# Will this change to a Trainium2 kernel pass its check?

The kernel runs 3 model parts in a row (vith, minicpm2, bitnet) on the 8 cores of one Trainium2 chip. It is written with Tile and Bass and kept as a source tree under src/, which a build step joins into one file. The check builds it, runs it in the instruction-level simulator with the race detector on, and compares the outputs with a reference. The source before the change passes.

## The change

~~~diff
--- a/src/bitnet/ffn.py
+++ b/src/bitnet/ffn.py
@@ -45,7 +45,7 @@
     accumulate(k.nc, acc, pairs)
     k.nc.vector.tensor_add(k.buf("b_y2")[:], acc, k.buf("b_x1")[:])
 def output(k, out):
-    every = box(k, "B0", CORES, Q_OWN)[: c.T]
+    every = box(k, "A1", CORES, Q_OWN)[: c.T]
     k.nc.scalar.copy(every[:, 0, :], k.buf("b_y2")[:])
     root.send(k, [(lambda rank: every[:, rank, :], k.buf("b_y2")[:])], own=False)
     k.nc.sync.dma_start(out=out[:, :], in_=every.rearrange("p r n -> p (r n)"))
--- a/src/bitnet/norm_in.py
+++ b/src/bitnet/norm_in.py
@@ -5,20 +5,13 @@
 from src.common.dims import CORES, OWN, P
 from src.common.exchange import box, scales, scatter, tiles
 from src.common.groups import A
-from src.common.residual import add_scaled
 from src.minicpm2 import ffn
 from src.minicpm2.config import C as M
 def run(k):
-    h, x1 = k.buf("b_h")[:], k.buf("m_x1A")[:]
-    acc = down.folded(k, ffn.arrived(k, A))
-    add_scaled(k, h, acc[:, :, :OWN], M.Y_SCALE, x1[:, :, :OWN])
+    h = k.buf("m_yA")[:]
+    down.add_folded(k, ffn.arrived(k, A), h, M.Y_SCALE, k.buf("m_x1A")[:])
     begun = k.wire.begin(tiles(box(k, "A0", CORES, n, OWN), h))
-    sq = norms.square(k, h)
-    add_scaled(k, k.buf("m_yA")[:], acc, M.Y_SCALE, x1)
-    yield
-    r = norms.inverse_rms(k, sq, [m % n for m in range(c.TILES)], c.EPS)
-    yield
-    k.wire.finish(begun, scales(k, "A", norms.turn(k, r)))
+    yield from norms.follow(k, begun, "A", norms.square(k, h), [m % n for m in range(c.TILES)], c.EPS)
 def send_rows(k):
     rows, d = k.buf("m_rowsA")[:OWN, :], n * P
     k.nc.gpsimd.tensor_copy(rows[:, d:], rows[:, : c.D - d])
--- a/src/bitnet/out_proj.py
+++ b/src/bitnet/out_proj.py
@@ -20,10 +20,10 @@
     sq = k.scratch((c.T, Q_OWN), F32, "row32", 3)
     nc.scalar.activation(sq[:], x1[:], ACT.Square, accum_out=k.buf("b_ssq")[:])
 def send(k):
-    begun = k.wire.begin(gather(box(k, "B1", CORES, Q_OWN)[: c.T], k.buf("b_x1h")[:], "R p n -> S p R n"))
+    begun = k.wire.begin(gather(box(k, "A1", CORES, Q_OWN)[: c.T], k.buf("b_x1h")[:], "R p n -> S p R n"))
     k.wire.finish(begun, sums(k, norms.turn(k, k.buf("b_ssq")[:])))
 def turn(k):
-    nc, rows, cols, step = k.nc, box(k, "B1", c.D)[: c.T, :], k.buf("b_h2T"), c.TILES // 4
+    nc, rows, cols, step = k.nc, box(k, "A1", c.D)[: c.T, :], k.buf("b_h2T"), c.TILES // 4
     for n, a in enumerate(range(0, c.TILES, step)):
         ps = k.bank("sc", (P, step, c.T), BF16)
         for i in range(step):
--- a/src/bitnet/plan.py
+++ b/src/bitnet/plan.py
@@ -16,23 +16,22 @@
     Load("b_wu", "bitnet_w_up", "(p k) n -> p k n"),
 ]
 def plan(a):
-    a.buf("b_kn", (P, PAIRS // 4, 4, c.HD), BF16, "v_qkv", "m_ffnB")
-    a.buf("b_kT", (P, PAIRS, PAST), BF16, "v_out", "b_attn")
-    a.buf("b_vn", (PAST, PAIRS, c.HD), BF16, "m_qkvB", "b_attn")
-    a.buf("b_wqkv", (P, c.TILES, Q_OWN + 2 * KV_OWN), BF16, "m_qkvA", "b_qkv")
-    a.buf("b_wo", (P, c.TILES, Q_OWN), BF16, "m_ffnA", "b_out")
-    a.buf("b_wg", (P, c.TILES, FF_OWN), BF16, "m_ffnA1", "b_ffn")
-    a.buf("b_wu", (P, c.TILES, FF_OWN), BF16, "b_attn", "b_ffn")
-    a.buf("b_wd", (c.FF_P, CORES, c.FF_TILES, Q_OWN), BF16, "b_out", "end")
+    a.buf("b_kn", (P, PAIRS // 4, 4, c.HD), BF16, "v_qkv", "v_ffnB")
+    a.buf("b_kT", (P, PAIRS, PAST), BF16, "v_ffnB", "b_attn")
+    a.buf("b_vn", (PAST, PAIRS, c.HD), BF16, "m_ffnA", "b_attn")
+    a.buf("b_wqkv", (P, c.TILES, Q_OWN + 2 * KV_OWN), BF16, "m_ffnA", "m_qkvB")
+    a.buf("b_wo", (P, c.TILES, Q_OWN), BF16, "b_attn", "b_out")
+    a.buf("b_wg", (P, c.TILES, FF_OWN), BF16, "b_attn", "b_ffn")
+    a.buf("b_wu", (P, c.TILES, FF_OWN), BF16, "b_out", "b_ffn")
+    a.buf("b_wd", (c.FF_P, CORES, c.FF_TILES, Q_OWN), BF16, "b_out", "b_ffn")
     a.buf("b_rope", (P, P), BF16, "start", "b_attn")
     a.buf("b_gm", (c.T, Q_OWN), BF16, "start", "b_out")
     a.buf("b_rms", (P, c.T), F32, "b_out", "b_ffn")
     a.buf("b_rms_diag", (c.T, c.T), F32, "b_out", "b_ffn")
-    a.buf("b_cs_row", (2, P), BF16, "start", "v_attn")
-    a.buf("b_cs", (P, 2), F32, "start", "v_attn")
-    a.buf("b_h", (P, IN_TILES, OWN), BF16, "m_ffnB", "b_qkv")
-    a.buf("b_hT", (P, IN_TILES, c.T), BF16, "m_ffnB", "b_qkv")
-    a.buf("b_qkv", (c.T, Q_OWN + 2 * KV_OWN), BF16, "m_ffnB", "b_attn")
+    a.buf("b_cs_row", (2, P), BF16, "start", "v_qkv")
+    a.buf("b_cs", (P, 2), F32, "start", "v_qkv")
+    a.buf("b_hT", (P, IN_TILES, c.T), BF16, "m_qkvB", "m_qkvB")
+    a.buf("b_qkv", (c.T, Q_OWN + 2 * KV_OWN), BF16, "m_qkvB", "b_attn")
     a.buf("b_cols", (P, c.HEADS + 2 * KV, SEQ), BF16, "b_attn", "b_attn")
     a.buf("b_turned", (P, c.HEADS + KV, SEQ), BF16, "b_attn", "b_attn")
     a.buf("b_mix", (P, c.HEADS, SEQ), BF16, "b_attn", "b_out")
@@ -40,9 +39,9 @@
     a.buf("b_x1", (c.T, Q_OWN), F32, "b_out", "end")
     a.buf("b_x1h", (c.T, Q_OWN), BF16, "b_out", "b_ffn")
     a.buf("b_ssq", (c.T, 1), F32, "b_out", "b_ffn")
-    a.buf("b_h2T", (P, c.TILES, c.T), BF16, "b_out", "b_ffn")
-    a.buf("b_hid", (c.FF_P, c.FF_TILES, c.T), BF16, "b_ffn", "end")
-    a.buf("b_y2", (c.T, Q_OWN), BF16, "end", "end")
+    a.buf("b_h2T", (P, c.TILES, c.T), BF16, "b_ffn", "b_ffn")
+    a.buf("b_hid", (c.FF_P, c.FF_TILES, c.T), BF16, "b_ffn", "m_ffnB")
+    a.buf("b_y2", (c.T, Q_OWN), BF16, "b_ffn", "end")
 def load_down(k, stream):
     tile, full = k.buf("b_wd"), c.FF_P * (c.FF_TILES - 1)
     rows = k.ins["bitnet_w_down"].rearrange("(r l) n -> r l n", r=CORES)
--- a/src/common/arena.py
+++ b/src/common/arena.py
@@ -1,7 +1,7 @@
 import random
 from dataclasses import dataclass
 from src.common.dims import P, size
-LIMIT = 184 * 1024
+LIMIT = 178.5 * 1024
 GRAIN = 64
 ORDERS = 600
 @dataclass
--- a/src/common/down.py
+++ b/src/common/down.py
@@ -1,5 +1,6 @@
 from src.common.dims import BANK_F32, BF16, CORES, P
 from src.common.matmul import accumulate, accumulate_last, fold
+from src.common.residual import add_scaled
 def plan(arena, cfg, g, first, last):
     arena.buf(f"{cfg.name}_hid{g.name}", (cfg.FF_P, cfg.FF_TILES - 1, g.tokens), BF16, first, last)
     arena.buf(f"{cfg.name}_last{g.name}", (cfg.FF_P, g.tokens), BF16, first, last)
@@ -30,9 +31,15 @@
     moving = [hidden(k, cfg, g, f) for f in range(cfg.FF_TILES)]
     buffers = [k.buf(f"{cfg.name}_{n}{g.name}") for n in ("hid", "last")]
     yield from partial(k, "down", moving, w, (*buffers, w_tile, part), part[:])
-def folded(k, recv):
-    tiles, mine = recv.shape[2], recv.shape[3]
-    acc = k.bank("ac", (P, tiles, mine))
+def folded(k, recv, tiles=slice(None)):
+    recv = recv[:, :, tiles, :]
+    acc = k.bank("ac", (P, recv.shape[2], recv.shape[3]))
     fold(k.nc, acc.rearrange("p m t -> p (m t)"), k.buf("ident")[:], [recv[:, r, :, :].rearrange("p m t -> p (m t)") for r in range(CORES)])
     return acc
+def add_folded(k, recv, out, scale, x):
+    n, step = recv.shape[2], min(recv.shape[2], BANK_F32 // recv.shape[3])
+    step = n // -(-n // step)
+    for a in range(0, n, step):
+        here = slice(a, min(n, a + step))
+        add_scaled(k, out[:, here, :], folded(k, recv, here), scale, x[:, here, :])
 
--- a/src/common/exchange.py
+++ b/src/common/exchange.py
@@ -3,12 +3,12 @@
 BOXES = {
     "A0": (P, 3072),
     "A1": (P, 3840),
-    "B0": (P, 3072),
-    "B1": (P, 3072),
+    "B0": (P, 4608),
+    "B1": (P, 4608),
     "X": (P, 320),
 }
 SCALES = {"A": 0, "B": 32}
-FLOATS = {"scales": (64, 256), "sums": (8, 96)}
+FLOATS = {"scales": (64, 384), "sums": (8, 96)}
 def plan(arena, first, last):
     for name, (p, cols) in BOXES.items():
         arena.buf(f"box_{name}", (p, cols), BF16, first, last)
--- a/src/common/groups.py
+++ b/src/common/groups.py
@@ -17,7 +17,8 @@
     @property
     def range(self):
         return range(self.first, self.first + self.chunks)
-A, B = Group("A", 0, 2), Group("B", 2, 2)
+HALVES = (Group("L", 0, 2), Group("H", 2, 2))
+A, B = Group("A", 0, 1), Group("B", 1, 3)
 GROUPS = (A, B)
 def group_of(t):
     return next(g for g in GROUPS if t in g.range)
--- a/src/minicpm2/ffn.py
+++ b/src/minicpm2/ffn.py
@@ -14,8 +14,7 @@
         if f == 0:
             r = norms.rows_of(k, g)
             nc.vector.scalar_tensor_tensor(both[:], r, 0.5, r, ALU.mult, ALU.mult)
-        pair = k.scratch((P, 2, g.tokens), F32, "row32", 3)
-        t, s = pair[: c.FF_P, 0, :], pair[: c.FF_P, 1, :]
+        t, s = (k.scratch((P, g.tokens), F32, tag, bufs)[: c.FF_P, :] for tag, bufs in (("row32", 3), ("p", 3)))
         nc.vector.tensor_mul(t, gate, r[: c.FF_P, :])
         nc.scalar.activation(t, t, ACT.Tanh, scale=0.5)
         nc.vector.tensor_mul(s, gate, both[: c.FF_P, :])
@@ -26,9 +25,9 @@
         yield
 def run(k, g):
     yield from up(k, g)
-    yield from down.project(k, c, g, k.buf("m_wdown"), k.buf("m_wdown"), k.buf("m_part"))
+    yield from down.project(k, c, g, k.buf("m_wdown"), k.buf("m_wdown"), k.buf(f"m_part{g.name}"))
 def send(k, g):
-    scatter_tiles(k, arrived(k, g), k.buf("m_part")[:])
+    scatter_tiles(k, arrived(k, g), k.buf(f"m_part{g.name}")[:])
 def arrived(k, g):
-    return box(k, "A1", CORES, c.TILES, g.mine)
+    return box(k, f"{g.name}1", CORES, c.TILES, g.mine)
 
--- a/src/minicpm2/handover.py
+++ b/src/minicpm2/handover.py
@@ -1,10 +1,8 @@
 from src.common import down, output, transpose
-from src.common.residual import add_scaled
 from src.minicpm2 import ffn
 from src.minicpm2.config import C as c
 def finish(k, g):
-    acc = down.folded(k, ffn.arrived(k, g))
-    add_scaled(k, k.buf(f"m_y{g.name}")[:], acc, c.Y_SCALE, k.buf(f"m_x1{g.name}")[:])
+    down.add_folded(k, ffn.arrived(k, g), k.buf(f"m_y{g.name}")[:], c.Y_SCALE, k.buf(f"m_x1{g.name}")[:])
 def turn_rows(k, g):
     yield from transpose.to_rows(k, k.buf(f"m_rows{g.name}"), k.buf(f"m_y{g.name}"))
 def send_rows(k, g):
--- a/src/minicpm2/out_proj.py
+++ b/src/minicpm2/out_proj.py
@@ -1,12 +1,11 @@
 from src.common import down, norms, vectors
 from src.common.dims import BF16, CORES, OWN, P
 from src.common.exchange import box, scatter_tiles, tiles
-from src.common.residual import add_scaled
 from src.minicpm2.config import C as c
 from src.minicpm2.config import MIX_P, MIX_TILES
 def project(k, g, t):
     n = MIX_TILES
-    mix, mixT, w, part = (k.buf(x) for x in (f"m_mix{g.name}", f"m_mixT{t % 2}", "m_wo", "m_part"))
+    mix, mixT, w, part = (k.buf(x) for x in (f"m_mix{g.name}", f"m_mixT{t % 2}", "m_wo", f"m_part{g.name}"))
     ps = k.bank("tr", (MIX_P, n, P), BF16)
     for i in range(n):
         k.nc.tensor.transpose(ps[:, i, :], mix[:, t - g.first, i * MIX_P : (i + 1) * MIX_P], k.buf("ident")[:])
@@ -17,8 +16,7 @@
     if t == g.range[-1]:
         scatter_tiles(k, box(k, f"{g.name}1", CORES, c.TILES, g.mine), part[:])
 def finish(k, g):
-    acc = down.folded(k, box(k, f"{g.name}1", CORES, c.TILES, g.mine))
-    add_scaled(k, k.buf(f"m_x1{g.name}")[:], acc, c.Y_SCALE, k.buf(f"m_x{g.name}")[:])
+    down.add_folded(k, box(k, f"{g.name}1", CORES, c.TILES, g.mine), k.buf(f"m_x1{g.name}")[:], c.Y_SCALE, k.buf(f"m_x{g.name}")[:])
 def normalize(k, g):
     x1, h2 = k.buf(f"m_x1{g.name}")[:], k.buf(f"m_h2{g.name}")[:]
     k.nc.vector.tensor_mul(h2, x1, norms.over_tokens(vectors.cols(k, "minicpm2_g_m"), g.mine))
--- a/src/minicpm2/plan.py
+++ b/src/minicpm2/plan.py
@@ -15,33 +15,32 @@
 ]
 OUT_LOADS = [Load("m_wo", "minicpm2_w_o", p=MIX_P)]
 DOWN_LOADS = [Load("m_wdown", "minicpm2_w_down", p=c.FF_P)]
-PHASES = {"A": ("v_ffnB", "m_qkvA", "m_qkvB", "m_ffnA", "m_ffnB"), "B": ("m_qkvA", "m_qkvB", "m_ffnA", "b_attn", "b_out")}
+PHASES = {"A": ("v_ffnB", "v_ffnB", "m_ffnA", "m_ffnA", "m_qkvB"), "B": ("m_ffnA", "m_qkvB", "b_out", "m_ffnB", "end")}
 def plan(a):
-    a.buf("m_cs_rows", (P, 2, CHUNKS, TURNED), BF16, "start", "v_attn")
+    a.buf("m_cs_rows", (P, 2, CHUNKS, TURNED), BF16, "start", "v_qkv")
     a.buf("m_cs", (P, 2, 2, c.T), BF16, "start", "m_qkvB")
     a.buf("m_perm", (P, P), BF16, "start", "m_qkvB")
-    a.buf("m_sign", (P, 3), F32, "start", "v_attn")
+    a.buf("m_sign", (P, 3), F32, "start", "v_qkv")
     a.buf("m_wqkv", (P, c.TILES, Q + 2 * K), BF16, "v_qkv", "m_qkvB")
-    a.buf("m_wo", (MIX_P, MIX_TILES, c.D), BF16, "v_qkv", "m_ffnA2")
+    a.buf("m_wo", (MIX_P, MIX_TILES, c.D), BF16, "v_qkv", "b_attn")
     for i in range(2):
-        a.buf(f"m_mixT{i}", (MIX_P, MIX_TILES, P), BF16, "m_qkvA", "m_ffnA2")
-    a.buf("m_wgu", (P, 2, c.TILES, c.FF_TILES * c.FF_P), BF16, "v_out", "b_out")
-    a.buf("m_wdown", (c.FF_P, c.FF_TILES, c.D), BF16, "v_ffnA", "b_out")
-    a.buf("m_qA", (P, c.T), BF16, "m_qkvA", "m_qkvB")
-    a.buf("m_qB", (c.HD, c.T), BF16, "m_qkvA", "m_qkvB")
-    a.buf("m_kk", (P, c.T), BF16, "m_qkvA", "m_qkvB")
-    a.buf("m_v", (P, CHUNKS, c.HD), BF16, "m_qkvA", "m_qkvB")
-    a.buf("m_part", (P, CORES, c.TILES, GROUPS[0].mine), BF16, "m_qkvA", "b_out")
+        a.buf(f"m_mixT{i}", (MIX_P, MIX_TILES, P), BF16, "v_ffnB", "b_attn")
+    a.buf("m_wgu", (P, 2, c.TILES, c.FF_TILES * c.FF_P), BF16, "v_out", "m_ffnB")
+    a.buf("m_wdown", (c.FF_P, c.FF_TILES, c.D), BF16, "v_ffnA", "m_ffnB")
+    a.buf("m_qA", (P, c.T), BF16, "v_ffnB", "m_qkvB")
+    a.buf("m_qB", (c.HD, c.T), BF16, "v_ffnB", "m_qkvB")
+    a.buf("m_kk", (P, c.T), BF16, "v_ffnB", "m_qkvB")
+    a.buf("m_v", (P, CHUNKS, c.HD), BF16, "v_ffnB", "m_qkvB")
     for g in GROUPS:
         n, (arrive, attn, out, ffn, leave) = g.mine, PHASES[g.name]
-        a.buf(f"m_x{g.name}", (P, c.TILES, n), BF16, arrive, "m_ffnA2")
-        a.buf(f"m_h{g.name}", (P, c.TILES, n), BF16, arrive, attn)
+        a.buf(f"m_part{g.name}", (P, CORES, c.TILES, n), BF16, attn, leave)
+        a.buf(f"m_x{g.name}", (P, c.TILES, n), BF16, arrive, "b_out")
         a.buf(f"m_mix{g.name}", (P, g.chunks, c.COLS), BF16, attn, out)
         a.buf(f"m_x1{g.name}", (P, c.TILES, n), F32, out, leave)
         a.buf(f"m_h2{g.name}", (P, c.TILES, n), BF16, out, ffn)
-        down.plan(a, c, g, *{"A": ("m_ffnA", "m_ffnA2"), "B": ("m_ffnA2", "b_out")}[g.name])
-        a.buf(f"m_y{g.name}", (P, c.TILES, n), BF16, leave, "b_ffn")
-        a.buf(f"m_rows{g.name}", (n, c.D + (1024 if g is GROUPS[0] else 0)), BF16, leave, "b_ffn")
+        down.plan(a, c, g, {"A": "m_ffnA", "B": "b_out"}[g.name], ffn)
+        a.buf(f"m_y{g.name}", (P, c.TILES, n), BF16, leave, "end")
+        a.buf(f"m_rows{g.name}", (n, c.D + (1024 if g is GROUPS[0] else 0)), BF16, leave, "end")
 def load_hidden(k, stream):
     tile = k.buf("m_wgu")
     copies = [(tile[:, i], k.ins[n].rearrange("(k p) n -> p k n", p=P)) for i, n in enumerate(("minicpm2_w_gate", "minicpm2_w_up"))]
--- a/src/minicpm2/qkv.py
+++ b/src/minicpm2/qkv.py
@@ -16,14 +16,14 @@
     return in_order(box(k, f"{g.name}0", CORES, n, g.mine), m % n, g)
 def heads(k, g):
     nc, w, kk = k.nc, k.buf("m_wqkv"), k.buf("m_kk")
-    acc = k.bank("mm", (P, 2, g.tokens))
+    raw = k.scratch((P, 2, g.tokens), BF16, "pT", 2)
     for i in (1, 0):
-        accumulate(nc, acc[:, i, :], [(w[:, m, i * P : (i + 1) * P], rows_in(k, g, m)) for m in range(c.TILES)])
+        acc = k.bank("mm", (P, g.tokens))
+        accumulate(nc, acc, [(w[:, m, i * P : (i + 1) * P], rows_in(k, g, m)) for m in range(c.TILES)])
         if i:
             r = norms.rows_of(k, g, ordered=True)
+        nc.vector.tensor_mul(raw[:, i, :], acc, r)
         yield
-    raw = k.scratch((P, 2, g.tokens), BF16, "pT", 2)
-    nc.vector.tensor_mul(raw[:], acc, norms.over_tiles(r, 2))
     yield from values(k, g, r)
     lo, hi, every = slice(0, c.HD), slice(c.HD, P), slice(0, P)
     outs = [(1, hi, kk[hi, g.cols]), (1, lo, k.buf("m_qB")[:, g.cols]), (0, every, k.buf("m_qA")[:, g.cols])]
--- a/src/minicpm2/rope.py
+++ b/src/minicpm2/rope.py
@@ -28,14 +28,14 @@
         yield
 def turn(k, raw, g, outs):
     nc, cs = k.nc, k.buf("m_cs")
-    other = k.bank("mm", (P, 2, g.tokens))
-    for i in range(2):
-        nc.tensor.matmul(other[:, i, :], lhsT=k.buf("m_perm")[:], rhs=raw[:, i, :], start=True, stop=True)
-    a = k.scratch((P, 2, g.tokens), F32, "row32", 3)
-    nc.vector.tensor_mul(a[:], raw, cs[:, :, 0, g.cols])
-    yield
-    b = k.scratch((P, 2, g.tokens), F32, "row32", 3)
-    nc.vector.tensor_mul(b[:], other, cs[:, :, 1, g.cols])
-    for i, rows, out in outs:
-        nc.vector.tensor_add(out, a[rows, i, :], b[rows, i, :])
+    for i in (1, 0):
+        other = k.bank("mm", (P, g.tokens))
+        nc.tensor.matmul(other, lhsT=k.buf("m_perm")[:], rhs=raw[:, i, :], start=True, stop=True)
+        a, b = (k.scratch((P, g.tokens), F32, "row32", 3) for _ in range(2))
+        nc.vector.tensor_mul(a[:], raw[:, i, :], cs[:, i, 0, g.cols])
+        nc.vector.tensor_mul(b[:], other, cs[:, i, 1, g.cols])
+        for tile, rows, out in outs:
+            if tile == i:
+                nc.vector.tensor_add(out, a[rows, :], b[rows, :])
+        yield
 
--- a/src/schedule.py
+++ b/src/schedule.py
@@ -6,9 +6,9 @@
 from src.bitnet import plan as b_plan
 from src.bitnet import qkv as b_qkv
 from src.bitnet import rope as b_rope
-from src.common import consts, down, vectors
+from src.common import consts, vectors
 from src.common.exchange import Wire
-from src.common.groups import A, B
+from src.common.groups import HALVES, A, B
 from src.common.matmul import keep_warm
 from src.common.order import gpsimd_behind
 from src.common.pipeline import Pipeline
@@ -32,8 +32,7 @@
 from src.vith import qkv as v_qkv
 from src.vith.config import C as V
 PHASES = [
-    "start", "v_qkv", "v_attn", "v_out", "v_ffnA", "v_ffnB",
-    "m_qkvA", "m_qkvB", "m_ffnA", "m_ffnA1", "m_ffnA2", "m_ffnB", "m_ffnB2", "b_qkv", "b_attn", "b_out", "b_ffn", "end",
+    "start", "v_qkv", "v_attn", "v_out", "v_ffnA", "v_ffnB", "m_ffnA", "m_qkvB", "b_attn", "b_out", "b_ffn", "m_ffnB", "end",
 ]
 DRAM = {"y0": (V.T, V.D), "y1": (M.T, M.D)}
 SENDS = 25
@@ -41,13 +40,11 @@
     stream, k.pipeline = Stream(k), Pipeline(k)
     vith_start(k, stream)
     k.wire = Wire(k, stack, SENDS, DRAM)
-    vith_middle(k, stream)
-    vith_to_minicpm2(k, stream)
+    vith(k, stream)
     minicpm2(k, stream)
-    minicpm2_to_bitnet(k, stream)
     bitnet(k, stream)
 def vith_start(k, stream):
-    pid = k.nc.gpsimd.partition_id()
+    pid, (low, high) = k.nc.gpsimd.partition_id(), HALVES
     v_norm_in.load(k)
     v_norm_in.load_gains(k)
     stream.issue(v_plan.QKV_LOADS)
@@ -60,26 +57,25 @@
     v_plan.load_hidden(k, stream)
     consts.make(k)
     v_norm_in.load_own_rows(k, pid)
-    stats = [v_norm_in.statistics(k, t) for t in A.range]
-    for t, (low, r) in zip(A.range, stats):
-        v_norm_in.apply(k, t, low, r)
-    stats = [v_norm_in.statistics(k, t) for t in B.range[:1]]
+    stats = [v_norm_in.statistics(k, t) for t in low.range]
+    for t, (mean, r) in zip(low.range, stats):
+        v_norm_in.apply(k, t, mean, r)
+    stats = [v_norm_in.statistics(k, t) for t in high.range[:1]]
     keep_warm(k, 12)
     v_norm_in.prepare(k)
-    run(v_norm_in.turn(k, A, 1))
-    stats += [v_norm_in.statistics(k, t) for t in B.range[1:]]
-    for t, (low, r) in zip(B.range, stats):
-        v_norm_in.apply(k, t, low, r)
+    run(v_norm_in.turn(k, low, 1))
+    stats += [v_norm_in.statistics(k, t) for t in high.range[1:]]
+    for t, (mean, r) in zip(high.range, stats):
+        v_norm_in.apply(k, t, mean, r)
     vectors.turn(k)
     v_qkv.prepare(k)
-    run(weave(v_qkv.run(k, A), *spread(v_norm_in.turn(k, B, 0), 3, count=3)))
+    run(weave(v_qkv.run(k, low), *spread(v_norm_in.turn(k, high, 0), 3, count=3)))
     small = chain(*(call(v_norm_in.turn_own_rows, k, g) for g in (A, B)), m_rope.make(k), call(b_rope.make, k))
-    run(weave(v_qkv.run(k, B), *spread(small, 2)))
+    run(weave(v_qkv.run(k, high), *spread(small, 2)))
 WINDOWS = [
-    900, *[430] * 5, 400, 400,
-    *[350] * 3, *[350] * 5,
-    *[300] * 4, *[455] * 10,
-    700, 900, 900, 1000, 1000, 0,
+    900, *[450] * 3, *[138] * 15,
+    *[400] * 8, *[280] * 4,
+    1900, 1850, 1400, 1400, 0,
 ]
 def load_later(k, stream):
     issue = lambda loads: lambda: stream.issue(loads)
@@ -90,80 +86,75 @@
     for _ in range(n):
         keep_warm(k, 1)
         yield
-def vith_middle(k, stream):
+def vith(k, stream):
     b_cache.load_keys(k, stream)
     stream.issue(m_plan.LOADS + m_plan.OUT_LOADS)
     load_later(k, stream)
     run(weave(v_attention.run(k), *spread(warm(k, 4), 1, times=4)))
     stream.window()
-    run(v_ffn.fold_bias(k))
     run(v_out_proj.project(k, A))
-    run(weave(v_out_proj.normalize(k, A), *spread(v_out_proj.project(k, B), 1)))
-    k.keys = b_cache.turn_keys(k)
-    fill = chain(limit(k.keys, 6), warm(k, 3))
-    run(weave(v_out_proj.normalize(k, B), *spread(fill, 1, times=3, count=3)))
-def vith_to_minicpm2(k, stream):
-    scale = m_qkv.scale_weights(k)
-    run(weave(v_ffn.run(k, A), *spread(stream.windows(5), 1, times=5), *spread(scale, 1, times=6, count=2)))
+    second, scale = v_out_proj.normalize(k, B), m_qkv.scale_weights(k)
+    run(weave(v_out_proj.normalize(k, A), *spread(v_out_proj.project(k, B), 1)), limit(second, 2), v_ffn.fold_bias(k))
+    script = [(1, second, 1), (2, second, 0), *spread(stream.windows(3), 3, times=3), *spread(scale, 1, times=6, count=2)]
+    run(weave(v_ffn.run(k, A), *script))
     first = chain(call(v_handover.finish, k, A), m_norm_in.run(k, A))
-    script = [*spread(stream.windows(2), 4, times=2), (5, first, 2), (6, first, 1), (7, first, 0)]
-    run(weave(v_ffn.run(k, B), *script))
-    run(weave(m_qkv.heads(k, A), *spread(stream.windows(3), 3, times=3)))
+    keys, attention = b_cache.turn_keys(k), m_attention.run(k, A)
+    script = [(2, first, 2), (3, first, 1), (4, first, 0), (6, m_qkv.heads(k, A), 0), *spread(attention, 7, times=6)]
+    script += [(13, m_out_proj.project(k, A, 0), 0), *spread(keys, 1, times=6, count=2), *spread(keys, 12, times=3)]
+    run(weave(v_ffn.run(k, B), *script, *spread(stream.windows(15), 1, times=15)), keys)
+def minicpm2(k, stream):
+    norms = m_out_proj.normalize(k, A)
+    m_out_proj.finish(k, A)
+    run(norms)
     v_handover.finish(k, B)
-    second = m_norm_in.run(k, B)
+    second, scale = m_norm_in.run(k, B), b_qkv.scale_weights(k)
     run(limit(second, 1))
-    first = m_out_proj.project(k, A, 0)
-    script = [(1, second, 1), (2, second, 0), *spread(stream.windows(5), 4, times=5), *spread(first, 5, times=4)]
-    run(weave(m_attention.run(k, A), *spread(warm(k, 3), 2, times=3), *script))
-def minicpm2(k, stream):
-    run(m_out_proj.project(k, A, 1))
-    rows = chain(*(v_handover.turn_rows(k, g) for g in (A, B)))
-    run(weave(m_qkv.heads(k, B), (2, rows, 2), (4, rows, 0)))
-    norms, second, ffn = m_out_proj.normalize(k, A), m_out_proj.normalize(k, B), m_ffn.run(k, A)
-    m_out_proj.finish(k, A)
-    run(limit(norms, 1))
-    first = m_out_proj.project(k, B, B.first)
-    script = [(1, norms, 1), (2, norms, 0), *spread(stream.windows(4), 5, times=4), *spread(first, 6, times=3)]
-    run(weave(m_attention.run(k, B), *script))
-    last = chain(first, m_out_proj.project(k, B, B.first + 1))
-    loads, scale = stream.windows(10), b_qkv.scale_weights(k)
-    send = chain(call(gpsimd_behind, k, down.hidden(k, M, A, 0)), call(v_handover.send_rows, k))
-    store = chain(call(gpsimd_behind, k, down.hidden(k, M, A, 3)), call(v_handover.store, k))
-    script = [(2, send, 0), (3, last, 0), (9, chain(call(m_out_proj.finish, k, B), limit(second, 1)), 0), (10, second, 1), (11, second, 0)]
-    script += [*spread(loads, 1, times=10), *spread(scale, 4, times=10, count=2), (9, store, 0)]
-    run(weave(ffn, *script))
+    script = [(1, second, 1), (2, second, 0), *spread(stream.windows(8), 1, times=8), *spread(scale, 1, times=10, count=2)]
+    run(weave(m_ffn.run(k, A), *script))
     m_ffn.send(k, A)
-def minicpm2_to_bitnet(k, stream):
-    ffn = m_ffn.run(k, B)
-    run(limit(ffn, 3))
-    run(weave(b_norm_in.run(k), (1, limit(k.keys, 2), 0)), k.keys, limit(ffn, 1))
+    first = b_norm_in.run(k)
+    run(weave(m_qkv.heads(k, B), (2, first, 1), (3, first, 1), (4, first, 0), *spread(stream.windows(4), 1, times=4)))
+    script = [(3, queries(k), 0)]
+    for t in B.range[:2]:
+        script += spread(m_out_proj.project(k, B, t), 3 * t + 2, times=4)
+    run(weave(m_attention.run(k, B), *script), m_out_proj.project(k, B, B.range[-1]))
+def queries(k):
     b_norm_in.in_order(k)
     b_qkv.run(k)
     b_qkv.send(k)
-    run(m_handover.turn_rows(k, A))
+    yield from m_handover.turn_rows(k, A)
     b_norm_in.send_rows(k)
-    m_handover.send_rows(k, A)
-    run(limit(ffn, 1), stream.windows(1))
+def bitnet(k, stream):
+    stream.window()
     b_attention.turn_heads(k)
-    run(weave(b_attention.attend(k), *spread(stream.windows(2), 1, times=2)))
+    run(weave(b_attention.attend(k), *spread(stream.windows(1), 1, times=1)))
     b_attention.send(k)
-    m_handover.store(k, A)
-    run(weave(limit(ffn, 3), *spread(stream.windows(2), 1, times=2)))
+    stream.window()
+    m_out_proj.finish(k, B)
+    run(m_out_proj.normalize(k, B))
     b_out_proj.project(k)
     b_out_proj.send(k)
-    run(ffn)
-    m_ffn.send(k, B)
-def bitnet(k, stream):
+    rows = chain(*(v_handover.turn_rows(k, g) for g in (A, B)))
+    run(rows)
+    v_handover.send_rows(k)
+    m_handover.send_rows(k, A)
+    ffn = m_ffn.run(k, B)
+    run(limit(ffn, 1), stream.windows(1), limit(ffn, 1))
     b_out_proj.turn(k)
-    run(stream.windows(1))
+    stream.window()
     b_out_proj.inverse_rms(k)
     for half in b_ffn.HALVES:
         b_ffn.up(k, half)
         b_ffn.send(k, half)
+    run(limit(ffn, 2))
+    b_ffn.down(k)
+    v_handover.store(k)
+    m_handover.store(k, A)
+    run(ffn)
+    m_ffn.send(k, B)
     m_handover.finish(k, B)
     run(m_handover.turn_rows(k, B))
     m_handover.send_rows(k, B)
-    b_ffn.down(k)
     m_handover.store(k, B)
     b_ffn.output(k, k.outs[2])
 
--- a/src/vith/ffn.py
+++ b/src/vith/ffn.py
@@ -28,7 +28,7 @@
         nc.scalar.activation(down.hidden(k, c, g, f), scaled[:], ACT.Gelu_apprx_tanh, bias=k.buf("v_bup")[:, f : f + 1])
         yield
 def run(k, g):
-    part = k.buf("v_part")
+    part = k.buf(f"v_part{g.name}")
     yield from up(k, g)
     yield from down.project(k, c, g, plan.w_down(k), k.buf("v_hidden"), part)
     scatter_tiles(k, box(k, f"{g.name}1", CORES, c.TILES, g.mine), part[:])
--- a/src/vith/plan.py
+++ b/src/vith/plan.py
@@ -40,17 +40,17 @@
     a.buf("v_qT", (c.HD, c.HEADS, c.T), BF16, "v_qkv", "v_attn")
     a.buf("v_kT", (c.HD, c.HEADS, c.T), BF16, "v_qkv", "v_attn")
     a.buf("v_v", (P, CHUNKS, c.COLS), BF16, "v_qkv", "v_attn")
-    a.buf("v_part", (P, CORES, c.TILES, GROUPS[0].mine), BF16, "v_ffnA", "m_qkvA")
     for g in GROUPS:
-        n, ffn, after = g.mine, f"v_ffn{g.name}", {"A": "v_ffnB", "B": "m_qkvA"}[g.name]
-        a.buf(f"v_xs{g.name}", (n, c.D), BF16, "start", "v_attn")
+        n, ffn, after = g.mine, f"v_ffn{g.name}", {"A": "v_ffnB", "B": "m_ffnA"}[g.name]
+        a.buf(f"v_xs{g.name}", (n, c.D), BF16, "start", "v_qkv")
         a.buf(f"v_x{g.name}", (P, c.TILES, n), F32, "start", "v_out")
         a.buf(f"v_mix{g.name}", (P, g.chunks, c.COLS), BF16, "v_attn", "v_out")
         a.buf(f"v_mixT{g.name}", (P, c.TILES, n), BF16, "v_out", "v_out")
         a.buf(f"v_x1{g.name}", (P, c.TILES, n), F32, "v_out", after)
         a.buf(f"v_h2{g.name}", (P, c.TILES, n), BF16, "v_out", ffn)
+        a.buf(f"v_part{g.name}", (P, CORES, c.TILES, n), BF16, ffn, after)
         down.plan(a, c, g, ffn, ffn)
-        a.buf(f"v_rows{g.name}", (n, c.D), BF16, "m_qkvB", "m_ffnA")
+        a.buf(f"v_rows{g.name}", (n, c.D), BF16, "m_qkvB", "b_out")
 def w_up(k):
     return k.buf("v_hidden")[:, 0, :].rearrange("p (k n) -> p k n", k=c.TILES)
 def w_down(k):
~~~

## Review

No result has been shown yet. The change regroups tokens into A with one chunk and B with three, moves buffers between phases and resizes the exchange boxes. Which files make up the source tree?

~~~text
$ wc -l src/*
    1 src/NAME
   89 src/bitnet/attention.py
   21 src/bitnet/cache.py
   13 src/bitnet/config.py
   51 src/bitnet/ffn.py
   31 src/bitnet/norm_in.py
   41 src/bitnet/out_proj.py
   51 src/bitnet/plan.py
   29 src/bitnet/qkv.py
   22 src/bitnet/rope.py
  206 src/build.py
   68 src/common/arena.py
   31 src/common/banks.py
   18 src/common/consts.py
   14 src/common/dims.py
   37 src/common/down.py
   73 src/common/exchange.py
   28 src/common/groups.py
   19 src/common/kernel.py
   19 src/common/layer.py
   25 src/common/matmul.py
   57 src/common/norms.py
    3 src/common/order.py
   10 src/common/output.py
   14 src/common/pipeline.py
   21 src/common/residual.py
   26 src/common/root.py
   63 src/common/softmax.py
   84 src/common/stream.py
   20 src/common/transpose.py
   32 src/common/vectors.py
   29 src/common/weave.py
   30 src/main.py
   17 src/minicpm2/attention.py
    6 src/minicpm2/config.py
   33 src/minicpm2/ffn.py
   13 src/minicpm2/handover.py
    9 src/minicpm2/norm_in.py
   26 src/minicpm2/out_proj.py
   48 src/minicpm2/plan.py
   41 src/minicpm2/qkv.py
   40 src/minicpm2/rope.py
  168 src/schedule.py
   23 src/vith/attention.py
    2 src/vith/config.py
   34 src/vith/ffn.py
   18 src/vith/handover.py
   60 src/vith/norm_in.py
   15 src/vith/out_proj.py
   60 src/vith/plan.py
   28 src/vith/qkv.py
 1917 total
~~~

In what order do the stages of the old schedule stand in lines 34 to 113?

~~~text
$ cat -n src/schedule.py | sed -n '34,113p'
34	PHASES = [
35	    "start", "v_qkv", "v_attn", "v_out", "v_ffnA", "v_ffnB",
36	    "m_qkvA", "m_qkvB", "m_ffnA", "m_ffnA1", "m_ffnA2", "m_ffnB", "m_ffnB2", "b_qkv", "b_attn", "b_out", "b_ffn", "end",
37	]
38	DRAM = {"y0": (V.T, V.D), "y1": (M.T, M.D)}
39	SENDS = 25
40	def program(k, stack):
41	    stream, k.pipeline = Stream(k), Pipeline(k)
42	    vith_start(k, stream)
43	    k.wire = Wire(k, stack, SENDS, DRAM)
44	    vith_middle(k, stream)
45	    vith_to_minicpm2(k, stream)
46	    minicpm2(k, stream)
47	    minicpm2_to_bitnet(k, stream)
48	    bitnet(k, stream)
49	def vith_start(k, stream):
50	    pid = k.nc.gpsimd.partition_id()
51	    v_norm_in.load(k)
52	    v_norm_in.load_gains(k)
53	    stream.issue(v_plan.QKV_LOADS)
54	    v_norm_in.load_bias(k)
55	    vectors.load(k)
56	    m_rope.load(k)
57	    b_rope.load(k)
58	    b_out_proj.load_gain(k)
59	    stream.issue(v_plan.LOADS)
60	    v_plan.load_hidden(k, stream)
61	    consts.make(k)
62	    v_norm_in.load_own_rows(k, pid)
63	    stats = [v_norm_in.statistics(k, t) for t in A.range]
64	    for t, (low, r) in zip(A.range, stats):
65	        v_norm_in.apply(k, t, low, r)
66	    stats = [v_norm_in.statistics(k, t) for t in B.range[:1]]
67	    keep_warm(k, 12)
68	    v_norm_in.prepare(k)
69	    run(v_norm_in.turn(k, A, 1))
70	    stats += [v_norm_in.statistics(k, t) for t in B.range[1:]]
71	    for t, (low, r) in zip(B.range, stats):
72	        v_norm_in.apply(k, t, low, r)
73	    vectors.turn(k)
74	    v_qkv.prepare(k)
75	    run(weave(v_qkv.run(k, A), *spread(v_norm_in.turn(k, B, 0), 3, count=3)))
76	    small = chain(*(call(v_norm_in.turn_own_rows, k, g) for g in (A, B)), m_rope.make(k), call(b_rope.make, k))
77	    run(weave(v_qkv.run(k, B), *spread(small, 2)))
78	WINDOWS = [
79	    900, *[430] * 5, 400, 400,
80	    *[350] * 3, *[350] * 5,
81	    *[300] * 4, *[455] * 10,
82	    700, 900, 900, 1000, 1000, 0,
83	]
84	def load_later(k, stream):
85	    issue = lambda loads: lambda: stream.issue(loads)
86	    hidden, values, down = (lambda f=f: f(k, stream) for f in (m_plan.load_hidden, b_cache.load_values, b_plan.load_down))
87	    first, b = (hidden, issue(m_plan.DOWN_LOADS)), b_plan.LOADS
88	    stream.later(WINDOWS, *first, issue(b[:3]), values, issue(b[3:4]), issue(b[4:5]), issue(b[5:]), down)
89	def warm(k, n):
90	    for _ in range(n):
91	        keep_warm(k, 1)
92	        yield
93	def vith_middle(k, stream):
94	    b_cache.load_keys(k, stream)
95	    stream.issue(m_plan.LOADS + m_plan.OUT_LOADS)
96	    load_later(k, stream)
97	    run(weave(v_attention.run(k), *spread(warm(k, 4), 1, times=4)))
98	    stream.window()
99	    run(v_ffn.fold_bias(k))
100	    run(v_out_proj.project(k, A))
101	    run(weave(v_out_proj.normalize(k, A), *spread(v_out_proj.project(k, B), 1)))
102	    k.keys = b_cache.turn_keys(k)
103	    fill = chain(limit(k.keys, 6), warm(k, 3))
104	    run(weave(v_out_proj.normalize(k, B), *spread(fill, 1, times=3, count=3)))
105	def vith_to_minicpm2(k, stream):
106	    scale = m_qkv.scale_weights(k)
107	    run(weave(v_ffn.run(k, A), *spread(stream.windows(5), 1, times=5), *spread(scale, 1, times=6, count=2)))
108	    first = chain(call(v_handover.finish, k, A), m_norm_in.run(k, A))
109	    script = [*spread(stream.windows(2), 4, times=2), (5, first, 2), (6, first, 1), (7, first, 0)]
110	    run(weave(v_ffn.run(k, B), *script))
111	    run(weave(m_qkv.heads(k, A), *spread(stream.windows(3), 3, times=3)))
112	    v_handover.finish(k, B)
113	    second = m_norm_in.run(k, B)
~~~

Lines 34 to 113 of schedule.py show the old order of stages up to m_norm_in.run(k, B), with streamed windows between. The new counts are 1+3+15+8+4+5=36 windows against a list of 1+3+15+8+4+5=36, so they match. How does stream.py order weight loads against the windows?

~~~text
$ cat -n src/common/stream.py | sed -n '1,80p'
1	from dataclasses import dataclass
2	from src.common.dims import P, size
3	RING = 8
4	FULL = (RING, 512 * 1024)
5	WINDOW = (6, 160 * 1024)
6	@dataclass
7	class Load:
8	    buf: str
9	    src: str
10	    layout: str = "(k p) n -> p k n"
11	    p: int = P
12	    cols: tuple = ()
13	class Stream:
14	    def __init__(self, k):
15	        self.k, self.n, self.at = k, 0, 0
16	        self.depth, self.piece = FULL
17	        self.sems = [k.tc.alloc_semaphore(f"stream{i}") for i in range(RING)]
18	        self.gate, self.open = k.tc.alloc_semaphore("gate"), 0
19	        self.todo, self.sizes, self.left = [], None, 0
20	    def later(self, kbs, *loads):
21	        self.depth, self.piece = WINDOW
22	        self.todo, self.sizes, self.next = list(loads), [kb * 1024 for kb in kbs], 0
23	        self.left = self.sizes[0]
24	    def window(self, n=1):
25	        for _ in range(n):
26	            with self.k.tc.tile_critical(name=f"window{self.open}", done={}):
27	                self.k.nc.tensor.nop().then_inc(self.gate, 1)
28	            self.open += 1
29	        while self.todo and self.next + (self.left <= 0) < self.open:
30	            self.todo.pop(0)()
31	    def windows(self, times):
32	        for _ in range(times):
33	            self.window()
34	            yield
35	    def fill(self, tile, copies):
36	        pieces = [(self._window_of(d), d, s) for dst, src in copies for d, s in split(dst, src, self.piece)]
37	        sync, self.n, opened = self.k.nc.sync, self.n + 1, 0
38	        sems = [self.sems[(self.at + i) % self.depth] for i in range(min(self.depth, len(pieces)))]
39	        self.at += len(pieces)
40	        done = {(s, 16 * len(range(j, len(pieces), self.depth))): [tile[:]] for j, s in enumerate(sems)}
41	        with self.k.tc.tile_critical(name=f"load{self.n}", done=done):
42	            for i, (window, dst, src) in enumerate(pieces):
43	                sem, turn = sems[i % self.depth], i // self.depth
44	                if turn:
45	                    sync.wait_ge(sem, 16 * turn)
46	                if window > opened:
47	                    sync.wait_ge(self.gate, window)
48	                    opened = window
49	                sync.dma_start(out=dst, in_=src).then_inc(sem, 16)
50	    def _window_of(self, dst):
51	        if self.sizes is None:
52	            return 0
53	        while self.left <= 0 and self.next + 1 < len(self.sizes):
54	            self.next += 1
55	            self.left += self.sizes[self.next]
56	        self.left -= total(dst)
57	        return self.next + 1
58	    def issue(self, loads):
59	        for buf in dict.fromkeys(load.buf for load in loads):
60	            tile, copies = self.k.buf(buf), []
61	            for load in (x for x in loads if x.buf == buf):
62	                src = self.k.ins[load.src].rearrange(load.layout, p=load.p)
63	                a, b = load.cols or (0, src.shape[2])
64	                copies.append((tile[: load.p, :, a:b], src))
65	            self.fill(tile, copies)
66	def total(v):
67	    n = size(v.dtype)
68	    for d in v.shape:
69	        n *= d
70	    return n
71	def split(dst, src, most):
72	    k, n = dst.shape[1], -(-total(dst) // most)
73	    step = max(1, k // n)
74	    whole = [(dst[:, i : min(i + step, k)], src[:, i : min(i + step, k)]) for i in range(0, k, step)]
75	    parts = -(-n // k)
76	    if parts == 1 or len(dst.shape) != 3:
77	        return whole
78	    wide = -(-dst.shape[2] // parts)
79	    return [(d[:, :, a : a + wide], s[:, :, a : a + wide]) for d, s in whole for a in range(0, dst.shape[2], wide)]
80	def burst(k, name, tile, copies, engine):
~~~

stream.py lines 50 to 57 assign each load piece to a window by a byte budget, and a reader ahead of its window would block. The config files supply numbers for each model. Which constants do they define?

~~~text
$ grep -rnE 'C = |[A-Z_]+ = |[a-z_]+: (int|float)|^    [A-Z][A-Z_]*\b|Config\(|Layer\(' src
src/minicpm2/config.py:2:C = Layer("minicpm2", T=512, D=1536, HEADS=3, HD=64, FF_P=120, FF_TILES=4, EPS=1e-6, SCALE=0.125, Y_SCALE=0.194)
src/minicpm2/config.py:3:TURNED = 32
src/minicpm2/config.py:4:Q, K = C.COLS, C.HD
src/minicpm2/config.py:5:IN_TILES = 10
src/minicpm2/config.py:6:MIX_P, MIX_TILES = 96, Q // 96
src/minicpm2/plan.py:7:ALL = ("core_a", "core_b", "hbm")
src/minicpm2/plan.py:8:SHARDS = {f"minicpm2_{n}": (None, ALL) for n in ("w_q", "w_k", "w_v", "w_gate", "w_up")}
src/minicpm2/plan.py:10:VECTORS = [("minicpm2_g_a", c.TILES, P), ("minicpm2_g_m", c.TILES, P)]
src/minicpm2/plan.py:11:LOADS = [
src/minicpm2/plan.py:16:OUT_LOADS = [Load("m_wo", "minicpm2_w_o", p=MIX_P)]
src/minicpm2/plan.py:17:DOWN_LOADS = [Load("m_wdown", "minicpm2_w_down", p=c.FF_P)]
src/minicpm2/plan.py:18:PHASES = {"A": ("v_ffnB", "m_qkvA", "m_qkvB", "m_ffnA", "m_ffnB"), "B": ("m_qkvA", "m_qkvB", "m_ffnA", "b_attn", "b_out")}
src/schedule.py:34:PHASES = [
src/schedule.py:38:DRAM = {"y0": (V.T, V.D), "y1": (M.T, M.D)}
src/schedule.py:39:SENDS = 25
src/schedule.py:78:WINDOWS = [
src/common/layer.py:5:    T: int
src/common/layer.py:6:    D: int
src/common/layer.py:7:    HEADS: int
src/common/layer.py:8:    HD: int
src/common/layer.py:9:    FF_P: int
src/common/layer.py:10:    FF_TILES: int
src/common/layer.py:11:    EPS: float
src/common/layer.py:12:    SCALE: float
src/common/layer.py:13:    Y_SCALE: float = 1.0
src/common/arena.py:4:LIMIT = 184 * 1024
src/common/arena.py:5:GRAIN = 64
src/common/arena.py:6:ORDERS = 600
src/common/arena.py:12:    first: int
src/common/arena.py:13:    last: int
src/common/arena.py:15:    offset: int = -1
src/common/arena.py:16:    held: int = -1
src/common/groups.py:6:    first: int
src/common/groups.py:7:    chunks: int
src/common/groups.py:20:A, B = Group("A", 0, 2), Group("B", 2, 2)
src/common/groups.py:21:GROUPS = (A, B)
src/common/dims.py:2:P = 128
src/common/dims.py:3:CORES = 8
src/common/dims.py:4:WORLD = [list(range(CORES))]
src/common/dims.py:7:ALU = mybir.AluOpType
(100 lines in all)
~~~

PSUM use changes because group B now holds more tokens. How large is each bank tag in banks.py and how many buffers does it have?

~~~text
$ cat -n src/common/banks.py | sed -n '1,31p'
1	from concourse import bass
2	from src.common.dims import BANK_F32, F32, P
3	RINGS = {
4	    "mm": 2,
5	    "sc": 3,
6	    "tr": 1,
7	    "ac": 1,
8	    "st": 1,
9	}
10	assert sum(RINGS.values()) == 8
11	class Banks:
12	    def __init__(self, tc, stack):
13	        self.pools = {
14	            name: stack.enter_context(tc.tile_pool(name=f"psum_{name}", bufs=n, space=bass.MemoryType.PSUM))
15	            for name, n in RINGS.items()
16	        }
17	    def take(self, ring, shape, dtype=F32):
18	        return self.whole(ring, shape, dtype)[1]
19	    def whole(self, ring, shape, dtype=F32):
20	        cols = 1
21	        for d in shape[1:]:
22	            cols *= d
23	        wide = BANK_F32 if dtype == F32 else 2 * BANK_F32
24	        assert cols <= wide, shape
25	        tile = self.pools[ring].tile([P, wide], dtype, name=ring, tag=ring)
26	        v = tile[: shape[0], :cols]
27	        if len(shape) == 3:
28	            v = v.rearrange("p (a b) -> p a b", a=shape[1])
29	        elif len(shape) == 4:
30	            v = v.rearrange("p (a b c) -> p a b c", a=shape[1], b=shape[2])
31	        return tile, v
~~~

The grep of the constants gave D=1536 for minicpm2, which is 12 tiles of 128. How does bitnet/plan.py shape its loads and load order?

~~~text
$ cat -n src/bitnet/plan.py | sed -n '1,51p'
1	from src.bitnet.config import C as c
2	from src.bitnet.config import FF_LAST, FF_OWN, IN_TILES, KV, KV_OWN, PAIRS, PAST, Q_OWN, SEQ
3	from src.common.dims import BF16, CORES, F32, OWN, P
4	from src.common.stream import Load
5	ALL = ("core_a", "core_b", "hbm")
6	SHARDS = {f"bitnet_{n}": (None, ALL) for n in ("w_q", "w_k", "w_v", "w_o", "w_gate", "w_up", "w_down")}
7	SHARDS |= {f"bitnet_{n}": (ALL, None, None, None) for n in ("k_past", "v_past")}
8	SHARDS["bitnet_g_m"] = (ALL,)
9	VECTORS = [("bitnet_g_a", c.TILES, P)]
10	LOADS = [
11	    Load("b_wqkv", "bitnet_w_q", cols=(0, Q_OWN)),
12	    Load("b_wqkv", "bitnet_w_k", cols=(Q_OWN, Q_OWN + KV_OWN)),
13	    Load("b_wqkv", "bitnet_w_v", cols=(Q_OWN + KV_OWN, Q_OWN + 2 * KV_OWN)),
14	    Load("b_wo", "bitnet_w_o"),
15	    Load("b_wg", "bitnet_w_gate", "(p k) n -> p k n"),
16	    Load("b_wu", "bitnet_w_up", "(p k) n -> p k n"),
17	]
18	def plan(a):
19	    a.buf("b_kn", (P, PAIRS // 4, 4, c.HD), BF16, "v_qkv", "m_ffnB")
20	    a.buf("b_kT", (P, PAIRS, PAST), BF16, "v_out", "b_attn")
21	    a.buf("b_vn", (PAST, PAIRS, c.HD), BF16, "m_qkvB", "b_attn")
22	    a.buf("b_wqkv", (P, c.TILES, Q_OWN + 2 * KV_OWN), BF16, "m_qkvA", "b_qkv")
23	    a.buf("b_wo", (P, c.TILES, Q_OWN), BF16, "m_ffnA", "b_out")
24	    a.buf("b_wg", (P, c.TILES, FF_OWN), BF16, "m_ffnA1", "b_ffn")
25	    a.buf("b_wu", (P, c.TILES, FF_OWN), BF16, "b_attn", "b_ffn")
26	    a.buf("b_wd", (c.FF_P, CORES, c.FF_TILES, Q_OWN), BF16, "b_out", "end")
27	    a.buf("b_rope", (P, P), BF16, "start", "b_attn")
28	    a.buf("b_gm", (c.T, Q_OWN), BF16, "start", "b_out")
29	    a.buf("b_rms", (P, c.T), F32, "b_out", "b_ffn")
30	    a.buf("b_rms_diag", (c.T, c.T), F32, "b_out", "b_ffn")
31	    a.buf("b_cs_row", (2, P), BF16, "start", "v_attn")
32	    a.buf("b_cs", (P, 2), F32, "start", "v_attn")
33	    a.buf("b_h", (P, IN_TILES, OWN), BF16, "m_ffnB", "b_qkv")
34	    a.buf("b_hT", (P, IN_TILES, c.T), BF16, "m_ffnB", "b_qkv")
35	    a.buf("b_qkv", (c.T, Q_OWN + 2 * KV_OWN), BF16, "m_ffnB", "b_attn")
36	    a.buf("b_cols", (P, c.HEADS + 2 * KV, SEQ), BF16, "b_attn", "b_attn")
37	    a.buf("b_turned", (P, c.HEADS + KV, SEQ), BF16, "b_attn", "b_attn")
38	    a.buf("b_mix", (P, c.HEADS, SEQ), BF16, "b_attn", "b_out")
39	    a.buf("b_mixT", (P, c.HEADS, c.T), BF16, "b_out", "b_out")
40	    a.buf("b_x1", (c.T, Q_OWN), F32, "b_out", "end")
41	    a.buf("b_x1h", (c.T, Q_OWN), BF16, "b_out", "b_ffn")
42	    a.buf("b_ssq", (c.T, 1), F32, "b_out", "b_ffn")
43	    a.buf("b_h2T", (P, c.TILES, c.T), BF16, "b_out", "b_ffn")
44	    a.buf("b_hid", (c.FF_P, c.FF_TILES, c.T), BF16, "b_ffn", "end")
45	    a.buf("b_y2", (c.T, Q_OWN), BF16, "end", "end")
46	def load_down(k, stream):
47	    tile, full = k.buf("b_wd"), c.FF_P * (c.FF_TILES - 1)
48	    rows = k.ins["bitnet_w_down"].rearrange("(r l) n -> r l n", r=CORES)
49	    copies = [(tile[:, :, f, :], rows[:, f * c.FF_P : (f + 1) * c.FF_P, :].rearrange("r p n -> p r n")) for f in range(c.FF_TILES - 1)]
50	    copies.append((tile[:FF_LAST, :, c.FF_TILES - 1, :], rows[:, full:, :].rearrange("r p n -> p r n")))
51	    stream.fill(tile, copies)
~~~

Load order is wqkv, wo, wg, wu. The main file joins pools and the arena. How does main.py set up the arena pool and the scratch pool?

~~~text
$ cat -n src/main.py | sed -n '1,30p'
1	from contextlib import ExitStack
2	from src import schedule
3	from src.bitnet import plan as b_plan
4	from src.common import consts, exchange, vectors
5	from src.common.arena import Arena
6	from src.common.banks import Banks
7	from src.common.kernel import Kernel
8	from src.minicpm2 import plan as m_plan
9	from src.vith import plan as v_plan
10	def input_shard_spec():
11	    return {**v_plan.SHARDS, **m_plan.SHARDS, **b_plan.SHARDS}
12	def make_plan():
13	    arena = Arena(schedule.PHASES)
14	    consts.plan(arena, schedule.PHASES[0], schedule.PHASES[-1])
15	    vectors.plan(arena, schedule.PHASES[0], schedule.PHASES[-1])
16	    vectors.declare([*v_plan.VECTORS, *m_plan.VECTORS, *b_plan.VECTORS])
17	    exchange.plan(arena, schedule.PHASES[0], schedule.PHASES[-1])
18	    v_plan.plan(arena)
19	    m_plan.plan(arena)
20	    b_plan.plan(arena)
21	    arena.solve()
22	    return arena
23	def tile_stack_vith_minicpm2_bitnet_kernel(tc, ins, outs):
24	    arena = make_plan()
25	    with ExitStack() as stack:
26	        arena.open(stack.enter_context(tc.tile_pool(name="arena", bufs=1)))
27	        small = stack.enter_context(tc.tile_pool(name="small", bufs=2))
28	        banks = Banks(tc, stack)
29	        stack.enter_context(tc.manual_schedule())
30	        schedule.program(Kernel(tc, ins, outs, arena, banks, small), stack)
~~~

The stream budget needs bitnet sizes. What are PAIRS, PAST, FF_OWN, Q_OWN and IN_TILES in bitnet/config.py?

~~~text
$ cat -n src/bitnet/config.py | sed -n '1,13p'
1	from src.common.dims import CORES
2	from src.common.layer import Layer
3	C = Layer("bitnet", T=96, D=2560, HEADS=20, HD=128, FF_P=128, FF_TILES=4, EPS=1e-6, SCALE=0.088388348)
4	IN_TILES = 12
5	KV = 5
6	GROUP = C.HEADS // KV
7	SEQ = C.T // CORES
8	PAST = 128
9	PAIRS = SEQ * KV
10	Q_OWN, KV_OWN = C.D // CORES, KV * C.HD // CORES
11	FF_OWN = 3456 // CORES
12	FF_LAST = FF_OWN - 3 * C.FF_P
13	SENDERS = C.T // 16
~~~

The config gives wqkv 2560*480*2 bytes=2400 KiB, behind 2880+1440=4320 KiB that end at window 19, so it likely spans windows 20 to 25. scale_weights now begins at step 1 of m_ffn A. Which engine runs it?

~~~text
$ cat -n src/bitnet/qkv.py | sed -n '1,29p'
1	from src.bitnet.config import C as c
2	from src.bitnet.config import IN_TILES, KV_OWN, Q_OWN, SEQ
3	from src.common import norms, vectors
4	from src.common.dims import CORES, OWN
5	from src.common.exchange import box, scatter
6	from src.common.matmul import accumulate
7	def scale_weights(k):
8	    w, gain = k.buf("b_wqkv"), vectors.cols(k, "bitnet_g_a")
9	    for m in range(c.TILES):
10	        k.nc.vector.tensor_scalar_mul(w[:, m, :], w[:, m, :], gain[:, m : m + 1])
11	        yield
12	def run(k):
13	    acc = k.bank("mm", (c.T, Q_OWN + 2 * KV_OWN))
14	    accumulate(k.nc, acc, [(k.buf("b_hT")[:, m % IN_TILES, :], k.buf("b_wqkv")[:, m, :]) for m in range(c.TILES)])
15	    k.nc.scalar.mul(k.buf("b_qkv")[:], acc, norms.column_of(k, "A", OWN, c.T))
16	def arrived(k):
17	    at, out = 0, []
18	    every = box(k, "A1", CORES * (Q_OWN + 2 * KV_OWN))[:SEQ, :]
19	    for n in (Q_OWN, KV_OWN, KV_OWN):
20	        out.append(every[:, at : at + CORES * n])
21	        at += CORES * n
22	    return out
23	def send(k):
24	    moves, at = [], 0
25	    for rows, n in zip(arrived(k), (Q_OWN, KV_OWN, KV_OWN)):
26	        out = rows.rearrange("b (r n) -> b r n", n=n)
27	        moves.append(scatter(out, k.buf("b_qkv")[:, at : at + n], "R (S b) n -> S b R n"))
28	        at += n
29	    k.wire.send(*moves)
~~~

scale_weights runs on the vector engine over b_wqkv, one tile per step, lines 9 to 11. If it waits for the whole load, the gates on the tensor engine must not depend on vector work behind it. Which steps of m_ffn use both engines?

~~~text
$ cat -n src/minicpm2/ffn.py | sed -n '1,33p'
1	from src.common import down, norms
2	from src.common.dims import ACT, ALU, CORES, F32, P
3	from src.common.exchange import box, scatter_tiles
4	from src.common.groups import by_owner
5	from src.common.matmul import accumulate
6	from src.minicpm2.config import C as c
7	def up(k, g):
8	    nc, h, w = k.nc, box(k, f"{g.name}0", CORES, c.TILES, g.mine), k.buf("m_wgu")
9	    both = k.scratch((P, g.tokens), F32, "norm_both", 2)
10	    for f in range(c.FF_TILES):
11	        cols = slice(f * c.FF_P, (f + 1) * c.FF_P)
12	        gate, rise = (k.bank("mm", (c.FF_P, g.tokens)) for _ in range(2))
13	        accumulate(nc, gate, [(w[:, 0, m, cols], by_owner(h, m)) for m in range(c.TILES)])
14	        if f == 0:
15	            r = norms.rows_of(k, g)
16	            nc.vector.scalar_tensor_tensor(both[:], r, 0.5, r, ALU.mult, ALU.mult)
17	        pair = k.scratch((P, 2, g.tokens), F32, "row32", 3)
18	        t, s = pair[: c.FF_P, 0, :], pair[: c.FF_P, 1, :]
19	        nc.vector.tensor_mul(t, gate, r[: c.FF_P, :])
20	        nc.scalar.activation(t, t, ACT.Tanh, scale=0.5)
21	        nc.vector.tensor_mul(s, gate, both[: c.FF_P, :])
22	        nc.vector.scalar_tensor_tensor(s, t, 1.0, s, ALU.add, ALU.mult)
23	        yield
24	        accumulate(nc, rise, [(w[:, 1, m, cols], by_owner(h, m)) for m in range(c.TILES)])
25	        nc.vector.tensor_mul(down.hidden(k, c, g, f), s, rise)
26	        yield
27	def run(k, g):
28	    yield from up(k, g)
29	    yield from down.project(k, c, g, k.buf("m_wdown"), k.buf("m_wdown"), k.buf("m_part"))
30	def send(k, g):
31	    scatter_tiles(k, arrived(k, g), k.buf("m_part")[:])
32	def arrived(k, g):
33	    return box(k, "A1", CORES, c.TILES, g.mine)
~~~

ffn.py shows gate and rise take the two mm banks and vector reads both, lines 12 to 25. Whether the vector engine keeps program order and how done marks a tile decide the cycle of waits. Where do the docs explain tile_critical with done, and manual_schedule?

~~~text
$ grep -rnE 'manual_schedule|done=|done:|tile_critical' docs
(library or docs, not printed)
~~~

The grep pointed to 02-tile.md lines 118 to 149 and 184. Does a reader of a tile in a done section wait for every key that lists it?

~~~text
$ cat -n docs/trainium-docs/programming-models/02-tile.md | sed -n '133,190p'
(library or docs, not printed)
~~~

The page confirmed that later code which depends on a done section's use of a listed tile waits until all the tile's keys are reached, and that a manual_schedule region without engines= keeps every engine's written order. So the b_wqkv wait on vector, ahead of the FFN's vector work, decides the run. Does the check stop in that cycle?

## Verdict

1. The change regroups the tokens, moves buffers and boxes, and starts b_qkv.scale_weights at step 1 of m_ffn.run(A) with the windows of its load. Previously 20 windows preceded that FFN, and scaling began at step 4.
2. New budget: hidden 2880 KiB and down 1440 KiB end at 900+3*450+15*138=4320, window 19. b_wqkv has 2560*480*2 bytes=2400 KiB and ends at 6720. At 400 per window that is window 25.
3. Before the FFN 1+3+15=19 windows are open. Step 1 opens window 20, then vector multiplies b_wqkv (bitnet/qkv.py line 10). stream.py line 40 lists the whole tile under every load semaphore, so that multiply waits for gate 25.
4. manual_schedule (main.py line 29) keeps the written order. Vector work of ffn.py line 25 stands behind the multiply, so the first rise bank is not released. Ring mm has two banks; tensor reaches the second rise at step 4 and stops, with window 22 open. Gate 25 is never reached: sync, vector and tensor wait on each other.
5. The list has 36 windows and 36 are opened.
6. Open and weighed as less likely: the SBUF plan under 178.5 KiB with scratch, phase lifetimes, the root send in A1, the number of sends, and pT reuse. The cycle weighs most.

Forecast: deadlock.

## The check

~~~text
tile_stack_vith_minicpm2_bitnet.py: 49 modules, 1746 lines
E   concourse.bass_interp.DeadlockException: Deadlock detected!
Core 7 deadlocked waiting for Sem148 (DVE_88), sem=170 is_ge 177 in I-2210
Core 7 deadlocked waiting for Sem101 (stream0), sem=192 is_ge 224 in I-11914
Core 7 deadlocked waiting for Sem148 (DVE_88), sem=170 is_ge 174 in I-2186
Core 7 deadlocked waiting for Sem148 (DVE_88), sem=170 is_ge 173 in I-2218
Core 7 deadlocked waiting for Sem109 (gate), sem=22 is_ge 23 in I-2139
(cores stuck: [0, 1, 2, 3, 4, 5, 6, 7]; every core's waits and its program are in check.log)
1 failed
~~~

## Finding the cause

Yes: tensor engine work stops with gate at 22, and a wait on stream0 needs 224 where it holds 192. The wait for gate 23 is I-2139. What do I-2210, I-11914, I-2186, I-2218 and I-2139 wait for?

~~~text
$ grep -rnE 'I-(2210|11914|2186|2218|2139)\b' check.log
17: Core 7 deadlocked waiting for Sem148 (DVE_88), sem=170 is_ge 177 in instruction I-2210
18: Core 7 deadlocked waiting for Sem101 (stream0), sem=192 is_ge 224 in instruction I-11914
19: Core 7 deadlocked waiting for Sem148 (DVE_88), sem=170 is_ge 174 in instruction I-2186
20: Core 7 deadlocked waiting for Sem148 (DVE_88), sem=170 is_ge 173 in instruction I-2218
21: Core 7 deadlocked waiting for Sem109 (gate), sem=22 is_ge 23 in instruction I-2139
130: I-2141:  SP DMACopy no_sync_deps=[I-2139] wait:S[stream1]>=192 out=[dt.bfloat16@b_wqkv_2121_set+8640:[[9600, 128], [480, 2], [1, 320]]] in=[dt.bfloat16@bitnet_w_q_set+737280:[[320, 128], [40960, 2], [1, 320]]] queue=qSPDynamicHW mode=Copy oob_is_err=True cce_op=AluOpType.bypass single_packet=False ant_dge_precooke
168: I-2219:  PE Matmult deps=[I-655] no_sync_deps=[I-2195,I-2218] out=[dt.float32@mm_2194_set:[[512, 120], [1, 128]]] in=[dt.bfloat16@box_A0_647_set+16:[[3072, 128], [192, 8], [1, 16]], dt.bfloat16@m_wgu_861_set+6360:[[11520, 128], [1, 120]]] start_tensor_calc=False stop_tensor_calc=False tile_size=(128, 128) tile_pos
204: I-2238:  PE Matmult deps=[I-655] no_sync_deps=[I-2218] wait:S[DVE_88]>=178 out=[dt.float32@mm_2236_set:[[512, 120], [1, 128]]] in=[dt.bfloat16@box_A0_647_set:[[3072, 128], [192, 8], [1, 16]], dt.bfloat16@m_wgu_861_set+240:[[11520, 128], [1, 120]]] start_tensor_calc=True stop_tensor_calc=False tile_size=(128, 128) 
206: I-2212: DVE TensorScalarPtr deps=[I-2210,I-2211] no_sync_deps=[I-2099] wait:S[Activation_88]>=63 out=[dt.float32@p_2208_set:[[128, 120], [1, 128]]] in=[dt.float32@row32_2207_set:[[128, 120], [1, 128]], 1, dt.float32@p_2208_set:[[128, 120], [1, 128]]] op0=AluOpType.add reverse0=False op1=AluOpType.mult reverse1=Fal
208: I-2239:  PE Matmult deps=[I-655] no_sync_deps=[I-2238,I-2218] out=[dt.float32@mm_2236_set:[[512, 120], [1, 128]]] in=[dt.bfloat16@box_A0_647_set+16:[[3072, 128], [192, 8], [1, 16]], dt.bfloat16@m_wgu_861_set+720:[[11520, 128], [1, 120]]] start_tensor_calc=False stop_tensor_calc=False tile_size=(128, 128) tile_posi
210: I-2240:  PE Matmult deps=[I-655] no_sync_deps=[I-2239,I-2218] out=[dt.float32@mm_2236_set:[[512, 120], [1, 128]]] in=[dt.bfloat16@box_A0_647_set+32:[[3072, 128], [192, 8], [1, 16]], dt.bfloat16@m_wgu_861_set+1200:[[11520, 128], [1, 120]]] start_tensor_calc=False stop_tensor_calc=False tile_size=(128, 128) tile_pos
212: I-2241:  PE Matmult deps=[I-655] no_sync_deps=[I-2218,I-2240] out=[dt.float32@mm_2236_set:[[512, 120], [1, 128]]] in=[dt.bfloat16@box_A0_647_set+48:[[3072, 128], [192, 8], [1, 16]], dt.bfloat16@m_wgu_861_set+1680:[[11520, 128], [1, 120]]] start_tensor_calc=False stop_tensor_calc=False tile_size=(128, 128) tile_pos
[cut]
~~~

The schedule needs a place for scaling where gate 25 is open and before queries. What do the changed lines of minicpm2 and queries look like in src/schedule.py?

~~~text
$ cat -n src/schedule.py | sed -n '88,145p'
88	        yield
89	def vith(k, stream):
90	    b_cache.load_keys(k, stream)
91	    stream.issue(m_plan.LOADS + m_plan.OUT_LOADS)
92	    load_later(k, stream)
93	    run(weave(v_attention.run(k), *spread(warm(k, 4), 1, times=4)))
94	    stream.window()
95	    run(v_out_proj.project(k, A))
96	    second, scale = v_out_proj.normalize(k, B), m_qkv.scale_weights(k)
97	    run(weave(v_out_proj.normalize(k, A), *spread(v_out_proj.project(k, B), 1)), limit(second, 2), v_ffn.fold_bias(k))
98	    script = [(1, second, 1), (2, second, 0), *spread(stream.windows(3), 3, times=3), *spread(scale, 1, times=6, count=2)]
99	    run(weave(v_ffn.run(k, A), *script))
100	    first = chain(call(v_handover.finish, k, A), m_norm_in.run(k, A))
101	    keys, attention = b_cache.turn_keys(k), m_attention.run(k, A)
102	    script = [(2, first, 2), (3, first, 1), (4, first, 0), (6, m_qkv.heads(k, A), 0), *spread(attention, 7, times=6)]
103	    script += [(13, m_out_proj.project(k, A, 0), 0), *spread(keys, 1, times=6, count=2), *spread(keys, 12, times=3)]
104	    run(weave(v_ffn.run(k, B), *script, *spread(stream.windows(15), 1, times=15)), keys)
105	def minicpm2(k, stream):
106	    norms = m_out_proj.normalize(k, A)
107	    m_out_proj.finish(k, A)
108	    run(norms)
109	    v_handover.finish(k, B)
110	    second, scale = m_norm_in.run(k, B), b_qkv.scale_weights(k)
111	    run(limit(second, 1))
112	    script = [(1, second, 1), (2, second, 0), *spread(stream.windows(8), 1, times=8), *spread(scale, 1, times=10, count=2)]
113	    run(weave(m_ffn.run(k, A), *script))
114	    m_ffn.send(k, A)
115	    first = b_norm_in.run(k)
116	    run(weave(m_qkv.heads(k, B), (2, first, 1), (3, first, 1), (4, first, 0), *spread(stream.windows(4), 1, times=4)))
117	    script = [(3, queries(k), 0)]
118	    for t in B.range[:2]:
119	        script += spread(m_out_proj.project(k, B, t), 3 * t + 2, times=4)
120	    run(weave(m_attention.run(k, B), *script), m_out_proj.project(k, B, B.range[-1]))
121	def queries(k):
122	    b_norm_in.in_order(k)
123	    b_qkv.run(k)
124	    b_qkv.send(k)
125	    yield from m_handover.turn_rows(k, A)
126	    b_norm_in.send_rows(k)
127	def bitnet(k, stream):
128	    stream.window()
129	    b_attention.turn_heads(k)
130	    run(weave(b_attention.attend(k), *spread(stream.windows(1), 1, times=1)))
131	    b_attention.send(k)
132	    stream.window()
133	    m_out_proj.finish(k, B)
134	    run(m_out_proj.normalize(k, B))
135	    b_out_proj.project(k)
136	    b_out_proj.send(k)
137	    rows = chain(*(v_handover.turn_rows(k, g) for g in (A, B)))
138	    run(rows)
139	    v_handover.send_rows(k)
140	    m_handover.send_rows(k, A)
141	    ffn = m_ffn.run(k, B)
142	    run(limit(ffn, 1), stream.windows(1), limit(ffn, 1))
143	    b_out_proj.turn(k)
144	    stream.window()
145	    b_out_proj.inverse_rms(k)
~~~

Scaling in the heads of group B needs enough steps there. Where do heads and values yield in minicpm2/qkv.py?

~~~text
$ cat -n src/minicpm2/qkv.py | sed -n '8,41p'
8	from src.minicpm2.config import C as c
9	from src.minicpm2.config import K, Q
10	def scale_weights(k):
11	    w, gain = k.buf("m_wqkv"), vectors.cols(k, "minicpm2_g_a")
12	    for m in range(c.TILES):
13	        k.nc.vector.tensor_scalar_mul(w[:, m, :], w[:, m, :], gain[:, m : m + 1])
14	        yield
15	def rows_in(k, g, m):
16	    return in_order(box(k, f"{g.name}0", CORES, n, g.mine), m % n, g)
17	def heads(k, g):
18	    nc, w, kk = k.nc, k.buf("m_wqkv"), k.buf("m_kk")
19	    raw = k.scratch((P, 2, g.tokens), BF16, "pT", 2)
20	    for i in (1, 0):
21	        acc = k.bank("mm", (P, g.tokens))
22	        accumulate(nc, acc, [(w[:, m, i * P : (i + 1) * P], rows_in(k, g, m)) for m in range(c.TILES)])
23	        if i:
24	            r = norms.rows_of(k, g, ordered=True)
25	        nc.vector.tensor_mul(raw[:, i, :], acc, r)
26	        yield
27	    yield from values(k, g, r)
28	    lo, hi, every = slice(0, c.HD), slice(c.HD, P), slice(0, P)
29	    outs = [(1, hi, kk[hi, g.cols]), (1, lo, k.buf("m_qB")[:, g.cols]), (0, every, k.buf("m_qA")[:, g.cols])]
30	    yield from rope.turn(k, raw[:], g, outs)
31	    nc.scalar.copy(kk[lo, g.cols], kk[hi, g.cols])
32	def values(k, g, r):
33	    nc, w = k.nc, k.buf("m_wqkv")
34	    acc = k.bank("mm", (c.HD, g.tokens))
35	    yield from accumulate_by(nc, acc, [(w[:, m, Q + K :], rows_in(k, g, m)) for m in range(c.TILES)], c.TILES // 2)
36	    cols = k.scratch((c.HD, g.tokens), BF16, "pT", 2)
37	    nc.vector.tensor_mul(cols[:], acc, r[: c.HD, :])
38	    ps = k.bank("tr", (P, g.chunks, c.HD), BF16)
39	    for t in range(g.chunks):
40	        nc.tensor.transpose(ps[:, t, :], cols[:, t * P : (t + 1) * P], k.buf("ident")[: c.HD, : c.HD])
41	    nc.scalar.copy(k.buf("m_v")[:, g.first : g.first + g.chunks, :], ps)
~~~

The log answered: vector I-11914 waits on stream0 and stream1 at 224, the b_wqkv copy I-2139 waits for gate 23, and matmul I-2218 on m_wgu waits for vector. The heads of B run behind every window of that load. Does the kernel pass with scaling there?

Every core stops in a cycle of three engines. Vector instruction I-11914 waits for stream0 and stream1 to reach 224, the end of the b_wqkv load. Its copy I-2139 on sync waits for gate 23, with the gate at 22. The tensor engine, which raises the gate, stands at I-2218, the second rise matmul of m_ffn.run(A), and waits for vector to release its mm bank behind I-11914. The change set this off in src/schedule.py line 112 by scaling from step 1. The windows before it are 1+3+15=19, and step 1 opens the 20th; 4320 KiB precede the load and its 2400 KiB at 400 per window need windows 20 to 25, the last of which opens at step 6.

~~~diff
--- a/src/schedule.py
+++ b/src/schedule.py
@@ -109,11 +109,12 @@
     v_handover.finish(k, B)
     second, scale = m_norm_in.run(k, B), b_qkv.scale_weights(k)
     run(limit(second, 1))
-    script = [(1, second, 1), (2, second, 0), *spread(stream.windows(8), 1, times=8), *spread(scale, 1, times=10, count=2)]
+    script = [(1, second, 1), (2, second, 0), *spread(stream.windows(8), 1, times=8)]
     run(weave(m_ffn.run(k, A), *script))
     m_ffn.send(k, A)
     first = b_norm_in.run(k)
-    run(weave(m_qkv.heads(k, B), (2, first, 1), (3, first, 1), (4, first, 0), *spread(stream.windows(4), 1, times=4)))
+    script = [(2, first, 1), (3, first, 1), (4, first, 0), *spread(stream.windows(4), 1, times=4), *spread(scale, 1, times=7, count=3)]
+    run(weave(m_qkv.heads(k, B), *script))
     script = [(3, queries(k), 0)]
     for t in B.range[:2]:
         script += spread(m_out_proj.project(k, B, t), 3 * t + 2, times=4)
~~~

The check likely passes. By the heads of B the tensor engine has opened 19+8=27 windows, more than the 25 that b_wqkv needs, so vector's wait ends. Seven times three steps cover the 20 weight tiles, and all are scaled before queries multiplies with them.

~~~text
tile_stack_vith_minicpm2_bitnet.py: 49 modules, 1747 lines
Relative error of output 0 in the simulator: 3.502e-03
Relative error of output 1 in the simulator: 3.964e-03
Relative error of output 2 in the simulator: 6.576e-03
1 passed
~~~

The fix was run again with one part left out at a time (lines of the changed kernel):
- src/schedule.py:112: needed; without it: E   concourse.bass_interp.DeadlockException: Deadlock detected!
- src/schedule.py:116: needed; without it: E   AssertionError: relative error 6.604320e-02 > 2e-2 in output 2

## Why

In src/schedule.py the change began b_qkv.scale_weights at step 1 of m_ffn.run(A), with the 20th window just opened, while the b_wqkv load needed windows up to the 25th. In the failing run I-11914 waited for stream0 at 224, I-2139 for gate 23 with gate at 22, and I-2218, just ahead of matmul I-2219 on m_wgu, for DVE_88, so the tensor engine raised the gate no further. Moving the scaling into m_qkv.heads(k, B), after 19+8=27 windows, made the check pass; without the edit of line 112 a deadlock returned. To carry away: scaling b_wqkv held where the tensor engine's program had the load's last gate before it, and failed where later gates stood behind matmuls that waited for vector work queued behind the scaling.

Read before the verdict: src/schedule.py:34-113, src/common/stream.py:1-80, src/common/banks.py:1-31, src/bitnet/plan.py:1-51, src/main.py:1-30, src/bitnet/config.py:1-13, src/bitnet/qkv.py:1-29, src/minicpm2/ffn.py:1-33, docs/trainium-docs/programming-models/02-tile.md:133-190.
